# Will this change to a Trainium2 kernel pass its check?

The kernel runs 3 model parts in a row (t5enc, olmod, granited) on the 8 cores of one Trainium2 chip. It is written with Tile and Bass and kept as a source tree under src/, which a build step joins into one file. The check builds it, runs it in the instruction-level simulator with the race detector on, and compares the outputs with a reference. The source before the change passes.

## The change

~~~diff
--- a/src/common/handover.py
+++ b/src/common/handover.py
@@ -2,13 +2,10 @@
 from src.common.types import I32, OWN
 def columns_to_rows(exchange, rows, mine):
     exchange.gather(rows[:], mine[: rows.shape[0], :])
-def add_rows(nc, banks, rows, moves, start=False):
-    chunks = banks[0].shape[1]
-    for c in range(chunks):
-        for h, bank in enumerate(banks):
-            half = rows[:, 1024 * h + c : 1024 * (h + 1) : chunks]
-            kw = dict(start=start and c == 0, stop=False, skip_group_check=True)
-            nc.tensor.matmul(bank[64 * h : 64 * (h + 1), c, :], half, moves, **kw)
+def open_columns(nc, banks, columns, ident):
+    for h, bank in enumerate(banks):
+        own = slice(64 * h, 64 * (h + 1))
+        nc.tensor.matmul(bank[own], ident[:, own], columns, start=True, stop=False, skip_group_check=True)
 def add_halves(nc, out, banks, halves, moves):
     n, chunks = moves.shape[1], banks[0].shape[1]
     for a in range(0, chunks, chunks // 2):
--- a/src/granited/stages.py
+++ b/src/granited/stages.py
@@ -19,9 +19,10 @@
     return k.sb("xt_in", [P, KCH, BATCH], BF16), k.mask
 def while_scattered(k):
     k.first_wkv = join_kv(k, k.w["wk", 0], k.w["wv", 0])
+    key_blocks(k, k.w["kc", 0], ALL_BLOCKS[1::2], "first")
     zero_backgrounds(k, ("qx", [BATCH * 32 + 32]), ("ptx", [4, 16 * 32 + 32]))
 def while_gathered(k):
-    key_blocks(k, k.w["kc", 0], ALL_BLOCKS, "first")
+    key_blocks(k, k.w["kc", 0], ALL_BLOCKS[::2], "first")
 def open_layers(k):
     k.landing = {}
     for name, shape in (("mg", [CORES, 2 * BATCH]), ("xm", [KCH, BATCH]), ("hg", [2, KCH * BATCH]), ("xa", [KCH, BATCH])):
--- a/src/olmod/config.py
+++ b/src/olmod/config.py
@@ -20,7 +20,7 @@
 NR = NG // NT
 NEG = -(2.0**100)
 AHEAD = 2
-WARM_B = 12
+WARM_B, WARM_D = 12, 5
 def input_shard_spec():
     cols, own, cache = (None, EVERY), (EVERY,), (None, EVERY, None, None)
     return {
--- a/src/olmod/oproj.py
+++ b/src/olmod/oproj.py
@@ -28,13 +28,13 @@
     k.r_a = k.sb("r_a", [B, 1], F32)
     inverse_rms(k, k.r_a[:], ss[:])
     nc.vector.tensor_copy(k.a_all[:], values(k.b_all))
-    k.diag = k.sb("diag", [B, B], BF16)
-    nc.vector.tensor_scalar(k.diag[:], k.ident_f[:B, :B], k.r_a[:], None, ALU.mult)
+    diag = k.sb("diag", [B, B], BF16)
+    nc.vector.tensor_scalar(diag[:], k.ident_f[:B, :B], k.r_a[:], None, ALU.mult)
     k.x1t = k.sb("x1t", [P, DC, B], BF16)
     for half in range(2):
         part = range(DC // 2 * half, DC // 2 * (half + 1))
         for i, cols in enumerate(columns(rows, DC, part)):
-            accumulate(nc, k.ps_x1[half][:, i, :], [(cols, k.diag[:])], start=False, skip_group_check=True)
+            accumulate(nc, k.ps_x1[half][:, i, :], [(cols, diag[:])], start=False, skip_group_check=True)
         copier(nc, half)[1](k.x1t[:, part.start : part.stop, :], k.ps_x1[half][:])
 def first_residual_rows(k):
     k.nc.gpsimd.memset(k.x1n[32:64], 0.0)
--- a/src/olmod/output.py
+++ b/src/olmod/output.py
@@ -1,11 +1,10 @@
-from src.common.handover import add_halves, add_rows
+from src.common.handover import add_halves, open_columns
 from src.common.types import ALU, BF16, F32, P
 from src.olmod.config import B, DC, NL
 from src.olmod.rows import ROWS2, inverse_rms, sum_squares, values
-def open_columns(k, n):
+def open_residual(k, n):
     k.ps_x2 = [k.ps("x2", [P, DC, n], F32) for _ in range(2)]
-    add_rows(k.nc, k.ps_x2, k.x, k.const["ident"][:B, :n], start=True)
-    add_rows(k.nc, k.ps_x2, k.a_all[:].rearrange("b r n -> b (r n)"), k.diag[:, :n])
+    open_columns(k.nc, [ps[:] for ps in k.ps_x2], k.x1t[:, :, :n], k.const["ident"])
 def second_residual(k, xt, mask):
     nc, n = k.nc, mask.shape[1]
     parts = k.sb("ss_parts", [ROWS2, 1], F32)
--- a/src/olmod/stages.py
+++ b/src/olmod/stages.py
@@ -4,11 +4,11 @@
 from src.olmod.attention import (
     denominators, keys_transpose, mix_to_rows, open_scores, scores, softmax, transpose_weights, weighted_values,
 )
-from src.olmod.config import AHEAD, B, DC, FH, HC, NG, NL, NR, NT, WARM_B
+from src.olmod.config import AHEAD, B, DC, FH, HC, NG, NL, NR, NT, WARM_B, WARM_D
 from src.olmod.consts import build_gains, build_rotation
 from src.olmod.mlp import down, finish_down, gate_up, silu_product, sum_partials, transpose_hidden
 from src.olmod.oproj import first_residual, first_residual_rows, output_projection, residual_on_pe
-from src.olmod.output import open_columns, second_residual
+from src.olmod.output import open_residual, second_residual
 from src.olmod.qkv import project_qk, project_v, rotate_qk, row_scales, transpose_x
 from src.olmod.rows import ROW, ROWS2
 def alloc_x(k):
@@ -95,14 +95,15 @@
     first_residual_rows(k)
     ex.settle(k.ss_mine, k.a_mine, k.b_mine, k.z_mine)
     xt, mask = hand_over()
-    open_columns(k, mask.shape[1])
-    idle("settle", "weights")
+    open_residual(k, mask.shape[1])
+    idle("settle", "first keys")
     k.d_mine = k.sb("d_mine", [B, ROW], F32)
     packed = sum_partials(k)
     place = lambda rank, half: halves(k.d_all, n, 64 * (rank // 4))(half)[:, rank % 4, :]
     ex.gather_pairs(k.d_all, halves(k.d_mine, n), place, rows=n)
     ex.close()
-    idle("keys")
+    idle("more keys")
+    warm_pe(k, WARM_D, k.zeros, ring="tp")
     second_residual(k, xt, mask)
     return xt, packed
 
--- a/src/schedule.py
+++ b/src/schedule.py
@@ -51,8 +51,8 @@
         "constants": lambda: granited.prepare(gran),
         "rotations": lambda: granited_consts.build_rotations(gran),
         "settle": lambda: t5enc_output.settle_outputs(enc),
-        "weights": lambda: granited.while_scattered(gran),
-        "keys": lambda: granited.while_gathered(gran),
+        "first keys": lambda: granited.while_scattered(gran),
+        "more keys": lambda: granited.while_gathered(gran),
     }
 def encoder_parts(enc):
     t5enc_output.alloc_outputs(enc)
~~~

## Review

The diff moves the x2 residual onto k.x1t, splits key_blocks between two idle slots and adds warm_pe with ring "tp" in src/olmod/stages.py. This read of that file around the hunk asks in what order open_residual, the idle parts, warm_pe and second_residual stand, and what the other warm_pe call passes.

~~~text
$ cat -n src/olmod/stages.py | sed -n '50,112p'
50	            scores(k, g // NT - 1, kt)
51	    row_scales(k)
52	    scores(k, NR - 1, kt)
53	    k.loads.take(2)
54	    softmax(k)
55	    idle("part 3")
56	    transpose_weights(k)
57	    for g in range(NG):
58	        weighted_values(k, g)
59	        if g == 3:
60	            denominators(k)
61	        if g - AHEAD in (NT - 1, 2 * NT - 1):
62	            k.loads.take()
63	    mix_to_rows(k)
64	    k.exchange.gather_rows(k.a_all, k.a_mine, B)
65	def feed_forward(k, idle):
66	    ex = k.exchange
67	    build_gains(k)
68	    idle("small loads", "part 4", "part 5")
69	    k.loads.take(2)
70	    idle("first loads")
71	    output_projection(k)
72	    ex.gather_rows(k.b_all, k.b_mine, B)
73	    residual_on_pe(k)
74	    warm_pe(k, WARM_B, k.zeros, ring="tp")
75	    first_residual(k)
76	    idle("constants")
77	    k.nc.scalar.preload_act_table_set("silu_and_others")
78	    gate_up(k, 0, range(DC))
79	    silu_product(k, 0)
80	    idle("rotations")
81	    gate_up(k, 1, range(DC // 2))
82	    transpose_hidden(k, 0)
83	    gate_up(k, 1, range(DC // 2, DC))
84	    silu_product(k, 1)
85	    k.nc.scalar.preload_act_table_set("natural_log_exp_and_others")
86	    down(k, range(3))
87	    transpose_hidden(k, 1)
88	    down(k, range(3, FH))
89	    k.z_mine = k.sb("z_mine", [B, CORES * NL], BF16)
90	    finish_down(k)
91	def finish(k, idle, hand_over):
92	    ex, n = k.exchange, B // 2
93	    part = lambda peer, half: halves(k.z_mine, n)(half)[:, NL * peer : NL * (peer + 1)]
94	    ex.pairs(k.z_all, part, lambda rank, half: halves(k.z_all, n)(half)[:, rank, :], rows=n)
95	    first_residual_rows(k)
96	    ex.settle(k.ss_mine, k.a_mine, k.b_mine, k.z_mine)
97	    xt, mask = hand_over()
98	    open_columns(k, mask.shape[1])
99	    idle("settle", "weights")
100	    k.d_mine = k.sb("d_mine", [B, ROW], F32)
101	    packed = sum_partials(k)
102	    place = lambda rank, half: halves(k.d_all, n, 64 * (rank // 4))(half)[:, rank % 4, :]
103	    ex.gather_pairs(k.d_all, halves(k.d_mine, n), place, rows=n)
104	    ex.close()
105	    idle("keys")
106	    second_residual(k, xt, mask)
107	    return xt, packed
~~~

The lines show feed_forward ending before finish, with open_columns (open_residual in the diff) directly after hand_over, "settle" and "weights" before sum_partials, and the other warm_pe with WARM_B and ring "tp" at line 74. The diff's output.py hunk builds ps_x2 there, so this read asks how second_residual uses ps_x2, n, and the banks.

~~~text
$ cat -n src/olmod/output.py | sed -n '1,50p'
1	from src.common.handover import add_halves, add_rows
2	from src.common.types import ALU, BF16, F32, P
3	from src.olmod.config import B, DC, NL
4	from src.olmod.rows import ROWS2, inverse_rms, sum_squares, values
5	def open_columns(k, n):
6	    k.ps_x2 = [k.ps("x2", [P, DC, n], F32) for _ in range(2)]
7	    add_rows(k.nc, k.ps_x2, k.x, k.const["ident"][:B, :n], start=True)
8	    add_rows(k.nc, k.ps_x2, k.a_all[:].rearrange("b r n -> b (r n)"), k.diag[:, :n])
9	def second_residual(k, xt, mask):
10	    nc, n = k.nc, mask.shape[1]
11	    parts = k.sb("ss_parts", [ROWS2, 1], F32)
12	    sum_squares(k, parts[:], k.d_all)
13	    halves = [parts[64 * h : 64 * h + B] for h in range(2)]
14	    for h in range(2):
15	        nc.vector.tensor_tensor(k.ss_m[64 * h : 64 * h + B], *halves, ALU.add)
16	    inverse_rms(k, k.ss_m[:], k.ss_m[:])
17	    rows = k.sb("y_rows", [64 + n, 4, NL], BF16)
18	    nc.vector.tensor_copy(rows[:], values(k.d_all)[: 64 + n])
19	    moves = k.sb("y_moves", [64 + n, n], BF16)
20	    nc.vector.tensor_scalar(moves[:], mask[: 64 + n], k.ss_m[: 64 + n], None, ALU.mult)
21	    add_halves(nc, xt, k.ps_x2, rows[:].rearrange("p r n -> p (r n)"), moves)
22	    nc.vector.scalar_tensor_tensor(k.res[:ROWS2], values(k.d_all), k.ss_m[:], k.x1n[:ROWS2], ALU.mult, ALU.add)
23	def store(k, queue):
24	    for n in range(2):
25	        rows = k.res[64 * n : 64 * n + B].rearrange("b r n -> b (r n)")
26	        queue.dma_start(out=k.out[:, 1024 * n : 1024 * (n + 1)], in_=rows)
~~~

From the names the diff changes or adds a reader for, this grep over the whole of src/ asks where x1t, x2, zeros, warm_pe, the "tp" ring, diag, add_rows, open_columns and key_blocks are allocated, defined and used, so that each lifetime and each bank can be traced.

~~~text
$ grep -rnE 'x1t|ps_x2|"x2"|\.zeros|warm_pe|"tp"|\bdiag\b|add_rows|open_columns|key_blocks|"first"|ALL_BLOCKS|"zeros"' src
src/olmod/stages.py:2:from src.common.matmul import warm_pe
src/olmod/stages.py:11:from src.olmod.output import open_columns, second_residual
src/olmod/stages.py:74:    warm_pe(k, WARM_B, k.zeros, ring="tp")
src/olmod/stages.py:98:    open_columns(k, mask.shape[1])
src/olmod/output.py:1:from src.common.handover import add_halves, add_rows
src/olmod/output.py:5:def open_columns(k, n):
src/olmod/output.py:6:    k.ps_x2 = [k.ps("x2", [P, DC, n], F32) for _ in range(2)]
src/olmod/output.py:7:    add_rows(k.nc, k.ps_x2, k.x, k.const["ident"][:B, :n], start=True)
src/olmod/output.py:8:    add_rows(k.nc, k.ps_x2, k.a_all[:].rearrange("b r n -> b (r n)"), k.diag[:, :n])
src/olmod/output.py:21:    add_halves(nc, xt, k.ps_x2, rows[:].rearrange("p r n -> p (r n)"), moves)
src/olmod/mlp.py:13:    steps = [[(k.x1t[:, c, :], w[c][:, cols]) for w in (k.wg, k.wu)] for c in chunks]
src/olmod/mlp.py:19:    tp = k.ps("tp", [P, FH, B], BF16)
src/olmod/consts.py:9:    k.zeros = filled(k, "zeros", [P, 512], BF16, 0.0)
src/olmod/plan.py:30:    "x1t": place(N.at, 1536),
src/olmod/plan.py:41:        "zeros": 1024, "ident_f": 512, "ones_f": 512, "row_b": 1536, "row_g": 1024, "kt_new": 3072, "v_new": 3072,
src/olmod/plan.py:50:        "nb": 32, "sums": 32, "den": 32, "diag_den": 384, "rden": 384, "mixt": 192, "ss_a": 32, "r_a": 32, "diag": 96, "y_moves": 64,
src/olmod/plan.py:55:    "tp": (7, 5, 6),
src/olmod/plan.py:58:    "x2": (0, 1),
src/olmod/attention.py:11:        ps = k.ps("tp", [P, n, P], BF16)
src/olmod/attention.py:49:        ps = k.ps("tp", [P, j1 - j0, PAIRS], BF16)
src/olmod/attention.py:57:    diag = k.sb("diag_den", [P, PAIRS], F32)
src/olmod/attention.py:58:    scale_rows(nc, diag[:], k.perm_f[:].rearrange("p s t i -> p (s t i)"), den[:])
src/olmod/attention.py:60:    sum_partitions(nc, ps[:], [diag[:]], k.ones_f[:])
src/olmod/attention.py:74:    ps = k.ps("tp", [B, HL, HD], BF16)
src/olmod/qkv.py:9:    ps = k.ps("tp", [P, DC, B], BF16)
src/olmod/qkv.py:41:    ps_v = k.ps("tp", [B, NL], F32)
src/olmod/qkv.py:50:    ps_t = k.ps("tp", [P, 2, B], F32)
src/olmod/oproj.py:11:        ps = k.ps("tp", [P, DC // 2, B], BF16)
src/olmod/oproj.py:31:    k.diag = k.sb("diag", [B, B], BF16)
src/olmod/oproj.py:32:    nc.vector.tensor_scalar(k.diag[:], k.ident_f[:B, :B], k.r_a[:], None, ALU.mult)
src/olmod/oproj.py:33:    k.x1t = k.sb("x1t", [P, DC, B], BF16)
src/olmod/oproj.py:37:            accumulate(nc, k.ps_x1[half][:, i, :], [(cols, k.diag[:])], start=False, skip_group_check=True)
src/olmod/oproj.py:38:        copier(nc, half)[1](k.x1t[:, part.start : part.stop, :], k.ps_x1[half][:])
src/common/handover.py:5:def add_rows(nc, banks, rows, moves, start=False):
src/common/matmul.py:13:def warm_pe(k, n, of, behind=None, ring="warm"):
src/granited/stages.py:6:from src.granited.keys import ALL_BLOCKS, join_kv, key_blocks
src/granited/stages.py:24:    key_blocks(k, k.w["kc", 0], ALL_BLOCKS, "first")
src/granited/stages.py:55:            key_blocks(k, w["kc", l + 1], ALL_BLOCKS[:2])
src/granited/stages.py:61:            key_blocks(k, w["kc", l + 1], ALL_BLOCKS[2:])
src/granited/norm.py:11:    full = k.sb("diag", [P, BATCH], F32)
(47 lines in all)
~~~

The grep shows x1t placed at plan.py:30, zeros at 41, the tp banks (7, 5, 6) at 55 and x2 on (0, 1) at 58, but its list was cut at 40 of 47 lines; output.py shows ps_x2 read by add_halves. Which bytes do zeros and x1t occupy?

~~~text
$ cat -n src/olmod/plan.py | sed -n '1,75p'
1	from src.common.arena import pack, place, places
2	from src.common.spans import A, B, C, D, E, F, G, H, I, J, K, L, M, N, O, Q, S
3	from src.olmod.config import AHEAD, NG
4	PAGE = 4096
5	def _pages(span):
6	    return [span.at + PAGE * g for g in range(span.size // PAGE)]
7	_KEYS = _pages(L) + _pages(K) + _pages(D)
8	_VALUES = [G.at, M.at + 8192] + _KEYS[:-AHEAD]
9	assert len(_KEYS) == len(_VALUES) == NG
10	PLACES = {
11	    "wqkv": places(8192, I.at, N.at, M.at),
12	    "k": places(PAGE, *_KEYS),
13	    "v": places(PAGE, *_VALUES),
14	    "kt": place(F.at, PAGE, 6),
15	    "wo": place(I.at, 8192),
16	    "z_mine": place(I.at + PAGE, PAGE),
17	    "gate": places(8192, F.at, F.at + 16384, L.at, K.at),
18	    "up": places(8192, F.at + 8192, M.at, L.at + 8192, K.at + 8192),
19	    "down": place(A.at, 8192, 3),
20	    "down_f": place(B.at, PAGE, 2),
21	    "x1n": place(B.at + 2 * PAGE, PAGE),
22	    "res": place(B.at + 3 * PAGE, 2048),
23	    "y_rows": place(B.at + 3 * PAGE + 2048, 2048),
24	    "sg": place(B.at + 4 * PAGE, PAGE),
25	    "xn": place(J.at, PAGE),
26	    "gains": place(S.end - 1024, 1024),
27	    "d_mine": place(E.at + 3072, 544),
28	    "e": place(N.at, 4352),
29	    "et": place(N.at + 4352, 3264),
30	    "x1t": place(N.at, 1536),
31	    "mt_all": place(N.at + 1536, 1536),
32	    "junk": place(N.at + 3072, 256, 2),
33	    "hidt": place(N.at + 3584, 384, 2),
34	}
35	PLACES |= pack(
36	    [C.whole], {"a_all": 4096, "b_all": 4160, "z_all": 4096, "d_all": 2080, "a_mine": 512, "b_mine": 544, "ss_m": 32}
37	)
38	PLACES |= pack(
39	    [(J.at + PAGE, J.end), Q.whole, H.whole],
40	    {
41	        "zeros": 1024, "ident_f": 512, "ones_f": 512, "row_b": 1536, "row_g": 1024, "kt_new": 3072, "v_new": 3072,
42	        "mask_b": 1280, "qm": 768, "rot": 512, "perm": 192, "cols": 32,
43	    },
44	)
45	PLACES |= pack([(E.at + 3072 + 544, E.end)], {"perm_f": 384, "mask_a": 64, "eps": 32})
46	PLACES |= pack(
47	    [(O.at, O.at + 3072), (S.at, S.end - 1024)],
48	    {
49	        "xt": 1536, "sq": 384, "ss_mine": 384, "ss_all": 384, "qkg": 768, "vn": 512, "ss_row": 32, "ss_junk": 384, "scales": 32, "mx": 32, "m": 32,
50	        "nb": 32, "sums": 32, "den": 32, "diag_den": 384, "rden": 384, "mixt": 192, "ss_a": 32, "r_a": 32, "diag": 96, "y_moves": 64,
51	        "ss_parts": 32, "hid": (1024, 2),
52	    },
53	)
54	BANKS = {
55	    "tp": (7, 5, 6),
56	    "b": (0, 1, 2, 3, 4),
57	    "sum": (2, 3),
58	    "x2": (0, 1),
59	}
~~~

The cut grep list points to the definition of warm_pe at src/common/matmul.py:13, and the diff adds a call with WARM_D and ring "tp". Which tile does it write and read, from which ring, and with which shape and dtype?

~~~text
$ cat -n src/common/matmul.py | sed -n '1,45p'
1	from src.common.types import F32, P
2	def accumulate(nc, acc, pairs, start=True, stop=True, **kw):
3	    pairs = list(pairs)
4	    for i, (a, b) in enumerate(pairs):
5	        last = nc.tensor.matmul(acc, a, b, start=start and i == 0, stop=stop and i == len(pairs) - 1, **kw)
6	    return last
7	def side_by_side(nc, accs, operands, start=True, stop=True, **kw):
8	    operands = list(operands)
9	    for i, step in enumerate(operands):
10	        for acc, (a, b) in zip(accs, step, strict=True):
11	            last = nc.tensor.matmul(acc, a, b, start=start and i == 0, stop=stop and i == len(operands) - 1, **kw)
12	    return last
13	def warm_pe(k, n, of, behind=None, ring="warm"):
14	    if not n:
15	        return
16	    ps = k.ps(ring, [P, 512], F32)
17	    if behind is not None:
18	        k.nc.tensor.matmul(ps[:, :8], of[: behind.shape[0], :P], behind, start=True, stop=True)
19	    for _ in range(n):
20	        k.nc.tensor.matmul(ps[:], of[:, :P], of[:], start=True, stop=True)
21	class Fillers:
22	    def __init__(self):
23	        self.queue = []
24	    def add(self, chunks):
25	        self.queue.extend(chunks)
26	    def run(self, budget):
27	        while self.queue and budget > 0.2:
28	            cost, emit = self.queue.pop(0)
29	            emit()
30	            budget -= cost
31	    def drain(self):
32	        self.run(1e9)
33	        assert not self.queue
~~~

warm_pe writes a [P, 512] tile in the "tp" ring and reads k.zeros, packed from J.at + PAGE by olmod plan.py:38-44; x1t lies at N.at and x2 on banks 0, 1. The granited stages in the idle slots may share these spans and banks. Which granited tiles lie on J, N, and which banks?

~~~text
$ cat -n src/granited/plan.py | sed -n '1,75p'
1	from src.common.arena import pack, place, places
2	from src.common.spans import A, B, C, D, E, F, G, H, I, J, K, L, M, N, O, Q, S
3	from src.granited.config import BATCH, KT_PITCH
4	PLACES = {
5	    "kc": places(8192, D.at, I.at),
6	    "wq": places(8192, K.at + 16384, K.at),
7	    "wo": places(8192, K.at + 8192, B.at + 8192),
8	    "wk": place(G.at, 2048),
9	    "wv": place(G.at + 2048, 2048),
10	    "vc": place(G.at + 4096, 8192),
11	    "wkv": place(M.at + 8192, 4096),
12	    "gains": place(H.end - 192, 192),
13	    "gain_g_a": place(H.end - 1216, 1024),
14	    "own_half": place(H.end - 1280, 64),
15	    "angles_wide": place(H.end - 1792, 512),
16	    "angles": place(H.end - 1920, 128),
17	    "wgu": places(16384, L.at, F.at, A.at, A.at + 16384),
18	    "wd": places(8192, F.at + 16384, M.at, C.at, C.at + 8192),
19	}
20	assert A.end == B.at
21	PLACES |= pack([(N.at, O.end)], {"mg": (1024, 2), "xm": (1024, 2), "hg": (2048, 2), "xa": (1024, 2), "out": 4096})
22	PLACES |= pack(
23	    [Q.whole, (B.at + 16384, B.end)],
24	    {
25	        "kt": 2 * BATCH * KT_PITCH, "rot_q0": 256, "rot_q1": 256, "rot_k": 256, "mask": 64, "ones_d": 256, "eps": 32,
26	        "keep": 256, "swap": 256, "cos_sin": 32, "rot_full": 256, "rep_m": 256, "xt_in": 1024, "x_own": 512,
27	    },
28	)
29	PLACES |= pack(
30	    [J.whole, S.whole, E.whole, (H.at, H.end - 1280)],
31	    {
32	        "ptx": 4352, "gain_g_m": 1024, "xr": (256, 2), "qx": 2112, "xg": 1024, "qkv": 192, "vrep": 256, "p": 512, "vxp": 256,
33	        "mixn": 128, "hz": 512, "th": 512, "zu": 512, "hid": 256, "last": 128, "mix_send": (256, 2), "x_send": (128, 2),
34	        "h_send": (256, 2), "fin": 512, "diag": (128, 2), "dsum": (32, 2), "hi": (64, 2), "lo": (64, 2), "root": (128, 2),
35	        "rstd": (128, 2), "bias": (32, 2), "sums": (32, 2), "pn": (32, 2), "tot": (32, 2), "rinv": (32, 2), "pr": (32, 2), "hr": (32, 2),
36	    },
37	)
38	BANKS = {
39	    "s": (0,),
40	    "kt": (2, 3),
41	    "first": (5, 6),
42	    "mm": (4, 5, 6),
43	    "small": (7,),
44	}
~~~

The diff's hunks of granited/stages.py, olmod/stages.py and schedule.py name while_scattered and while_gathered, hand_over, and prepare. This read asks which tiles they create and what zero_backgrounds writes.

~~~text
$ cat -n src/granited/stages.py | sed -n '1,66p'
1	from src.common.handover import select_half
2	from src.common.types import ACT, BF16, CORES, D, P
3	from src.granited.attention import new_values, project, rotate, scores, softmax, transpose_weights, weighted_values
4	from src.granited.config import BATCH, KCH, LAYERS
5	from src.granited.consts import build_constants, build_patterns, gain_tile, zero_backgrounds
6	from src.granited.keys import ALL_BLOCKS, join_kv, key_blocks
7	from src.granited.mlp import down, gather_hidden, hidden
8	from src.granited.norm import scaled_input
9	from src.granited.oproj import gather_mix, project_out
10	from src.granited.residual import add_and_gather, finish, own_slice, transpose_own
11	def prepare(k):
12	    build_constants(k)
13	    build_patterns(k)
14	    zero_backgrounds(k, ("rot_q0", [P]), ("rot_q1", [P]), ("rot_k", [P]))
15	    k.first_gain = gain_tile(k, "g_a", 0)
16	    k.own_half = k.sb("own_half", [64 + BATCH, BATCH], BF16)
17	    select_half(k.nc, k.own_half[:], k.const["ident"], k.program.index())
18	def input_tile(k):
19	    return k.sb("xt_in", [P, KCH, BATCH], BF16), k.mask
20	def while_scattered(k):
21	    k.first_wkv = join_kv(k, k.w["wk", 0], k.w["wv", 0])
22	    zero_backgrounds(k, ("qx", [BATCH * 32 + 32]), ("ptx", [4, 16 * 32 + 32]))
23	def while_gathered(k):
24	    key_blocks(k, k.w["kc", 0], ALL_BLOCKS, "first")
25	def open_layers(k):
26	    k.landing = {}
27	    for name, shape in (("mg", [CORES, 2 * BATCH]), ("xm", [KCH, BATCH]), ("hg", [2, KCH * BATCH]), ("xa", [KCH, BATCH])):
28	        for l in range(2):
29	            k.landing[name, l] = k.sb(name, [P, *shape], BF16)
30	    k.landing["out", 0] = k.sb("out", [BATCH, D], BF16)
31	    k.exchange.open(list(k.landing.values()), sends=4 * LAYERS)
32	def run(k, xt, halves):
33	    w, xr = k.w, None
34	    own = own_slice(k, halves)
35	    for l in range(LAYERS):
36	        gain = gain_tile(k, "g_a", l) if l else k.first_gain
37	        wkv = join_kv(k, w["wk", l], w["wv", l]) if l else k.first_wkv
38	        mg, xm, hg = (k.landing[name, l % 2] for name in ("mg", "xm", "hg"))
39	        xg, parts = scaled_input(k, xt, gain, BATCH)
40	        qkv, r = project(k, xg, parts, w["wq", l], wkv)
41	        rotate(k, qkv, r)
42	        s = scores(k)
43	        vx = new_values(k, qkv, r)
44	        p, pn, sums = softmax(k, s)
45	        transpose_weights(k, p)
46	        gather_mix(k, weighted_values(k, w["vc", l], pn, sums, vx), mg)
47	        if l == 0:
48	            xr = transpose_own(k, own)
49	        gain = gain_tile(k, "g_m", l)
50	        ps, last = project_out(k, mg, w["wo", l])
51	        k.loads.batch(last)
52	        xr = add_and_gather(k, ps, xr, xm)
53	        gather_hidden(k, hidden(k, xm, gain, [w["wgu", l, half] for half in range(2)]), hg)
54	        if l + 1 < LAYERS:
55	            key_blocks(k, w["kc", l + 1], ALL_BLOCKS[:2])
56	        ps, last = down(k, hg, [w["wd", l, a] for a in range(2)])
57	        k.loads.batch(last)
58	        if l + 1 < LAYERS:
59	            xt = k.landing["xa", l % 2]
60	            xr = add_and_gather(k, ps, xr, xt)
61	            key_blocks(k, w["kc", l + 1], ALL_BLOCKS[2:])
62	        else:
63	            finish(k, ps, xr)
64	    k.exchange.close()
~~~

Granited plan.py:29-32 packs ptx, 4352 bytes, first from J.whole; olmod zeros starts at J.at + PAGE if packed in order; while_scattered (stages.py:22) writes ptx before warm_pe. The landing mg and olmod x1t both name N.at. Does pack place in dict order, at which alignment?

~~~text
$ cat -n src/common/arena.py | sed -n '1,60p'
1	import math
2	from dataclasses import dataclass
3	import concourse.bass as bass
4	from src.common.spans import SHARED
5	from src.common.types import P, size_of
6	BANK_BYTES = 2048
7	BANKS = 8
8	@dataclass(frozen=True)
9	class Place:
10	    slots: tuple
11	    size: int
12	def place(at, size, slots=1):
13	    return Place(tuple(at + i * size for i in range(slots)), size)
14	def places(size, *at):
15	    return Place(at, size)
16	def pack(spans, sizes):
17	    spans, out = [list(s) for s in spans], {}
18	    for name, size in sizes.items():
19	        size, slots = size if isinstance(size, tuple) else (size, 1)
20	        size = -(-size // 32) * 32
21	        span = next((s for s in spans if s[1] - s[0] >= size * slots), None)
22	        assert span, f"no room for {name} ({size} x {slots}): {spans}"
23	        out[name] = place(span[0], size, slots)
24	        span[0] += size * slots
25	    return out
26	class Arena:
27	    def __init__(self, tc, stack):
28	        self.sbuf = stack.enter_context(tc.tile_pool(name="arena", bufs=1))
29	        self.psum = stack.enter_context(tc.tile_pool(name="banks", bufs=1, space=bass.MemoryType.PSUM))
30	        self.made = 0
31	    def _label(self, name):
32	        self.made += 1
33	        return f"{name}_{self.made}"
34	    def sbuf_tile(self, name, shape, dtype, at):
35	        label = self._label(name)
36	        return self.sbuf.tile(shape, dtype, name=label, tag=label, offset=at)
37	    def psum_tile(self, name, shape, dtype, bank):
38	        label = self._label(name)
39	        return self.psum.tile(shape, dtype, name=label, tag=label, offset=bank * BANK_BYTES)
40	class Plan:
41	    def __init__(self, prefix, places, banks):
42	        self.prefix, self.places, self.banks, self.turn = prefix, places, banks, {}
43	        for name, p in places.items():
44	            assert all(at % 32 == 0 and 0 <= at and at + p.size <= SHARED.at for at in p.slots), (prefix, name, p)
45	    def take(self, kind, name, slot, n):
46	        if slot is None:
47	            slot = self.turn[kind, name] = (self.turn.get((kind, name), -1) + 1) % n
48	        return slot % n
49	    def sb(self, arena, name, shape, dtype, slot=None, skip=0):
50	        where = self.places[name]
51	        size = math.prod(shape[1:]) * size_of(dtype)
52	        assert shape[0] <= P and skip + size <= where.size, f"{self.prefix}.{name}: {skip} + {size} bytes in {where}"
53	        at = where.slots[self.take("sb", name, slot, len(where.slots))] + skip
54	        return arena.sbuf_tile(f"{self.prefix}_{name}", shape, dtype, at)
55	    def ps(self, arena, name, shape, dtype, slot=None):
56	        ring = self.banks[name]
57	        size = math.prod(shape[1:]) * size_of(dtype)
58	        bank = ring[self.take("ps", name, slot, len(ring))]
59	        assert bank * BANK_BYTES + size <= BANKS * BANK_BYTES, f"{self.prefix}.{name}: bank {bank} + {size} bytes"
60	        return arena.psum_tile(f"{self.prefix}_ps_{name}", shape, dtype, bank)
~~~

The hunk of src/schedule.py lists some of the idle parts, and finish takes a hand_over whose body has not been read; open_layers claims mg at N.at where x1t lies. When do hand_over and open_layers run relative to open_residual and the idle part "more keys"?

~~~text
$ cat -n src/schedule.py | sed -n '22,100p'
22	    program = Program(tc, stack)
23	    enc = Layer(program, "t5enc", t5enc_plan.PLACES, t5enc_plan.BANKS, ins, outs[0], lanes=10)
24	    olmo = Layer(program, "olmod", olmod_plan.PLACES, olmod_plan.BANKS, ins, outs[1])
25	    gran = Layer(program, "granited", granited_plan.PLACES, granited_plan.BANKS, ins, outs[2])
26	    enc.loads, olmo.loads, gran.loads = t5enc_inputs.load_list(enc), olmod_inputs.load_list(olmo), granited_inputs.load_list(gran)
27	    stack.enter_context(tc.manual_schedule())
28	    build_shared(program)
29	    t5enc.start(enc)
30	    t5enc.open_attention(enc)
31	    t5enc.attend(enc)
32	    part = encoder_parts(enc)
33	    first_loads = lambda: olmo.loads.until("k", behind=enc.last_mm)
34	    olmod.alloc_x(olmo)
35	    t5enc.feed_forward(enc, [olmo.xn, olmo.ss_all], first_loads, lambda: first_rows(enc, olmo, part))
36	    late = idle_work(enc, gran, part)
37	    idle = lambda *names: [late.pop(name)() for name in names]
38	    encoder_to_olmo(enc, olmo, part)
39	    olmod.attend(olmo, idle)
40	    olmod.feed_forward(olmo, idle)
41	    xt = olmo_to_granite(olmo, gran, idle)
42	    gran.loads.beside = t5enc_output.store_outputs(enc, enc.nc.sync)
43	    granited.run(gran, xt, olmo.res)
44	    assert not late, list(late)
45	    for layer in (enc, olmo, gran):
46	        layer.loads.close()
47	def idle_work(enc, gran, part):
48	    return {f"part {n}": part for n in range(TH, TT)} | {
49	        "small loads": lambda: granited_inputs.load_small(gran),
50	        "first loads": lambda: gran.loads.take(START),
51	        "constants": lambda: granited.prepare(gran),
52	        "rotations": lambda: granited_consts.build_rotations(gran),
53	        "settle": lambda: t5enc_output.settle_outputs(enc),
54	        "weights": lambda: granited.while_scattered(gran),
55	        "keys": lambda: granited.while_gathered(gran),
56	    }
57	def encoder_parts(enc):
58	    t5enc_output.alloc_outputs(enc)
59	    parts = iter(range(len(DOWN_PARTS)))
60	    def part(send=True):
61	        n = next(parts)
62	        t5enc_output.down_part(enc, n)
63	        if send:
64	            t5enc_output.send_output(enc, n)
65	        return enc.yown[n]
66	    return part
67	def first_rows(enc, olmo, part):
68	    columns_to_rows(enc.exchange, olmo.xn, part(send=False))
69	    olmod_inputs.load_rows(olmo)
70	    olmod_consts.build_constants(olmo)
71	    olmod_consts.build_attention_constants(olmo)
72	def encoder_to_olmo(enc, olmo, part):
73	    olmo.loads.until("v")
74	    for _ in range(1, TH):
75	        part(send=False)
76	    olmo.loads.take(AHEAD + 2)
77	    olmod_consts.build_late_constants(olmo)
78	    enc.nc.scalar.preload_act_table_set("natural_log_exp_and_others")
79	    olmod.project(olmo)
80	    enc.exchange.close()
81	    olmod.alloc_landing(olmo)
82	    t5enc_output.open_outputs(enc, olmo.landing)
83	    for n in range(TH):
84	        t5enc_output.send_output(enc, n)
85	    olmod.alloc_sends(olmo)
86	def olmo_to_granite(olmo, gran, idle):
87	    xt, packed = olmod.finish(olmo, idle, lambda: granited.input_tile(gran))
88	    gran.nc.scalar.preload_act_table(ACT.Sqrt)
89	    gran.loads.take(GATHERED, behind=packed)
90	    granited.open_layers(gran)
91	    olmod_output.store(olmo, olmo.nc.sync)
92	    return xt
~~~

pack places in dict order, and olmo_to_granite calls open_layers after finish, so mg follows open_residual; arena.py:36 gives each tile a fresh tag and a fixed offset. For the ptx and zeros overlap in the granited and olmod plans, how long is span J, and does zero_backgrounds allocate its tiles itself?

~~~text
$ grep -rnE 'zero_backgrounds|sb\(name|\bJ\b|class Span|Span\(|SIZES|sizes|background\b|backgrounds|SHARED' src
src/olmod/plan.py:2:from src.common.spans import A, B, C, D, E, F, G, H, I, J, K, L, M, N, O, Q, S
src/olmod/plan.py:25:    "xn": place(J.at, PAGE),
src/olmod/plan.py:39:    [(J.at + PAGE, J.end), Q.whole, H.whole],
src/common/spans.py:3:class Span:
src/common/spans.py:16:    return Span(at, size)
src/common/spans.py:26:J = _span(6144)
src/common/spans.py:34:SHARED = _span(512)
src/common/arena.py:4:from src.common.spans import SHARED
src/common/arena.py:16:def pack(spans, sizes):
src/common/arena.py:18:    for name, size in sizes.items():
src/common/arena.py:44:            assert all(at % 32 == 0 and 0 <= at and at + p.size <= SHARED.at for at in p.slots), (prefix, name, p)
src/common/consts.py:1:from src.common.spans import SHARED
src/common/consts.py:6:    t = k.sb(name, shape, dtype)
src/common/consts.py:11:    ones = arena.sbuf_tile("ones", [P, P], BF16, SHARED.at)
src/common/consts.py:13:    ident = arena.sbuf_tile("ident", [P, P], BF16, SHARED.at + 256)
src/granited/stages.py:5:from src.granited.consts import build_constants, build_patterns, gain_tile, zero_backgrounds
src/granited/stages.py:14:    zero_backgrounds(k, ("rot_q0", [P]), ("rot_q1", [P]), ("rot_k", [P]))
src/granited/stages.py:22:    zero_backgrounds(k, ("qx", [BATCH * 32 + 32]), ("ptx", [4, 16 * 32 + 32]))
src/granited/stages.py:29:            k.landing[name, l] = k.sb(name, [P, *shape], BF16)
src/granited/norm.py:27:    root, r = (k.sb(name, [P, ms.shape[1]], F32) for name in ("root", "rstd"))
src/granited/mlp.py:23:    hz, th, zu = (k.sb(name, [P, P], F32) for name in ("hz", "th", "zu"))
src/granited/consts.py:17:def zero_backgrounds(k, *shapes):
src/granited/consts.py:19:        t = k.sb(name, [P, *shape], BF16)
src/granited/plan.py:2:from src.common.spans import A, B, C, D, E, F, G, H, I, J, K, L, M, N, O, Q, S
src/granited/plan.py:30:    [J.whole, S.whole, E.whole, (H.at, H.end - 1280)],
src/granited/attention.py:52:    bias, sums, pn = (k.sb(name, [P, 1], F32) for name in ("bias", "sums", "pn"))
src/granited/attention.py:72:    tot, rinv, pr = (k.sb(name, [P, 1], F32) for name in ("tot", "rinv", "pr"))
src/t5enc/norm.py:29:    hi, lo = (k.sb(name, [P, n], BF16, slot=slot) for name in ("hi", "lo"))
src/t5enc/inputs.py:23:        t = k.sb(name.replace("_", ""), [P, b - a, DC], BF16, skip=2 * DC * a)
src/t5enc/plan.py:2:from src.common.spans import A, B, C, D, E, F, G, H, I, J, K, M, N, O, Q, S
src/t5enc/plan.py:6:assert J.end == K.at == _MIX + 54272
src/t5enc/ffn.py:16:    scratch = [k.sb(name, [P, HALF], F32)[:] for name in ("ge", "gs", "us")]
~~~

spans.py:26 gives J 6144 bytes, so zeros is J.at+4096 to J.at+5120 and ptx J.at to J.at+4352, sharing 256 bytes; consts.py:19 allocates ptx through k.sb. The later warm_pe reads zeros. What do the library docs say of a tile used after another takes its bytes?

~~~text
$ grep -rnE 'overlap|released|stale|after release|use.after|deadlock|reclaim|overwritten|another tile' docs
(library or docs, not printed)
~~~

The docs lines at docs/SKILL.md:167 pointed to manual_schedule and pool.tile with an offset but did not show the rule for a stale tile. Does the library's source say whether a read of zeros after ptx takes its bytes is a stale read or a wait cycle?

~~~text
$ grep -rnE 'manual_schedule|[Oo]verlap.*(tile|offset)|(tile|offset).*[Oo]verlap|after.*(its|was|been) releas|later tile|use.after|same bytes|newer tile' lib/concourse
(library or docs, not printed)
~~~

The library grep did not show the rule for a tile read after another is placed on its bytes, so that point stays open. The lines do show zeros and ptx sharing J.at+4096 to J.at+4352, with ptx allocated before the added warm_pe. Does the check refuse this as a cycle of tile waits, or report a bad read?

## Verdict

1. The change opens x2 from x1t, moves half of the first key blocks before sum_partials, and adds warm_pe on k.zeros after "more keys".
2. x1t (olmod plan.py:30, N.at) shares bytes with mg (granited plan.py:21), but schedule.py:90 opens mg after finish has returned, and open_residual stands before that. Closed against mg; a writer of other tiles at N was not traced.
3. The added warm_pe takes a tp bank, 7, 5 or 6 (olmod plan.py:55); "first" uses 5 and 6 (granited plan.py:41). The copies that free those banks were not read. The early kt write in Q and the changed rounding of the residual also stay open; all three are likely harmless.
4. Heaviest risk: span J is 6144 bytes (spans.py:26). pack fills in order (arena.py:18-24), so zeros is J.at+4096 to J.at+5120 (olmod plan.py:39-41) and ptx is J.at to J.at+4352 (granited plan.py:30-32). They share 256 bytes. Before, the zeros reader seen in finish's file was stages.py:74, ahead of ptx.
5. Now while_scattered (granited stages.py:22, consts.py:19) allocates ptx in "first keys", and the new warm_pe reads zeros afterwards (matmul.py:20). ptx must wait until zeros is free, while the last reader of zeros stands later in the manual order. The scheduler likely finds a cycle. A bad read is the alternative, as the rule was not seen in the library.

Forecast: deadlock.

## The check

~~~text
tile_stack_t5enc_olmod_granited.py: 49 modules, 2341 lines
E   concourse.bass_interp.DeadlockException: Deadlock detected!
E   Tile granited_ptx_573_5113 (needed by I-5114, InstActivation from src/granited/consts.py:21) is waiting for a slot of tag 'granited_ptx_573' (without tag= or offset=, a tile's tag is its name) of pool 'arena' (bufs=1); live tiles on the bytes of that tag's free slots: olmod_zeros_357_2119.
E   If tiles on the same bytes must be live at the same time, give one of them other bytes, for example with offset= or a larger ring window.
Core 0 deadlocked waiting for tile slot granited_ptx_573_5113 (space=SB, bytes=557056, tag=Some("granited_ptx_573_arena_95")) in I-5114
(cores stuck: [0]; every core's waits and its program are in check.log)
1 failed
~~~

## Finding the cause

The message names ptx from src/granited/consts.py:21 waiting for olmod_zeros, which the added warm_pe keeps live. ident_f and ones_f fill the 1024 bytes after zeros in the olmod pack, so exchanging them with zeros could clear ptx. Where in src/olmod are ident_f, ones_f and the other zeros neighbours read?

~~~text
$ grep -rnE 'ident_f|ones_f|k\.zeros|row_b|row_g|kt_new|v_new|mask_b|k\.qm\b|k\.rot\b|k\.perm\b|k\.cols' src/olmod
src/olmod/stages.py:18:    k.v_dram = k.nc.dram_tensor("v_new_rows", [B, NL], BF16)
src/olmod/stages.py:74:    warm_pe(k, WARM_B, k.zeros, ring="tp")
src/olmod/stages.py:106:    warm_pe(k, WARM_D, k.zeros, ring="tp")
src/olmod/inputs.py:24:    k.row_b = k.sb("row_b", [1, 6, P], BF16)
src/olmod/inputs.py:25:    k.row_g = k.sb("row_g", [1, 2, NL], BF16)
src/olmod/inputs.py:28:        moves += [Load(k.row_b, k.ins[name][:, :], part=k.row_b[:, i, 64 * h : 64 * h + 64]) for h in range(2)]
src/olmod/inputs.py:30:        moves.append(Load(k.row_b, k.ins[name][:].rearrange("(o h e) -> o h e", o=1, h=HL), part=k.row_b[:, i : i + 2, :]))
src/olmod/inputs.py:31:    moves += [Load(k.row_g, row(k.ins[name]), part=k.row_g[:, i, :]) for i, name in enumerate(("g_a2", "g_m2"))]
src/olmod/consts.py:6:    k.ident_f = k.sb("ident_f", [P, P], F32)
src/olmod/consts.py:7:    nc.vector.tensor_copy(k.ident_f[:], k.const["ident"][:])
src/olmod/consts.py:8:    k.ones_f = filled(k, "ones_f", [P, P], F32, 1.0)
src/olmod/consts.py:9:    k.zeros = filled(k, "zeros", [P, 512], BF16, 0.0)
src/olmod/consts.py:15:    rows_to_all(nc, flat(ps), flat(k.row_g), k.const["ones"])
src/olmod/consts.py:20:    nc.vector.tensor_scalar(k.row_b[:, 1, 64:128], k.row_b[:, 1, 64:128], -1.0, None, ALU.mult)
src/olmod/consts.py:22:    rows_to_columns(nc, ps, [k.row_b[:, i, :] for i in range(6)], k.const["ones"][0:1, 0:1])
src/olmod/consts.py:26:    k.rot = k.sb("rot", [P, P], F32)
src/olmod/consts.py:27:    swaps = [(slice(lo, lo + 64), k.ident_f[:, 64 - lo : 128 - lo]) for lo in (0, 64)]
src/olmod/consts.py:28:    rotation(nc, k.rot[:], k.ident_f[:], swaps, cols[:, 0:1], cols[:, 1:2])
src/olmod/consts.py:32:    k.kt_new = zeroed("kt_new", [P, NG, GP, SG])
src/olmod/consts.py:33:    k.qm = zeroed("qm", [P, NR, NT, 32])
src/olmod/consts.py:34:    k.v_new = zeroed("v_new", [P, NG, HD])
src/olmod/consts.py:42:    b = k.mask_b = filled(k, "mask_b", [P, 5, GP, SG], BF16, 1.0, nc.gpsimd)
src/olmod/consts.py:50:    by_row = k.ident_f[:].rearrange("p (t s i) -> p s t i", t=NT, s=4)[:, :NR]
src/olmod/consts.py:53:    k.perm = k.sb("perm", [P, NR, NT, GP], BF16)
src/olmod/consts.py:54:    k.nc.vector.tensor_copy(k.perm[:], k.perm_f[:])
src/olmod/plan.py:41:        "zeros": 1024, "ident_f": 512, "ones_f": 512, "row_b": 1536, "row_g": 1024, "kt_new": 3072, "v_new": 3072,
src/olmod/plan.py:42:        "mask_b": 1280, "qm": 768, "rot": 512, "perm": 192, "cols": 32,
src/olmod/attention.py:21:        b = k.mask_b[:, :4] if i < 4 else k.mask_b[:, 4:]
src/olmod/attention.py:26:        cols = lambda g: kt[g][:, 4 * i : 4 * i + 4, :] if i < 4 else k.kt_new[:, g]
src/olmod/attention.py:27:        step = [(k.qm[:, rnd, t, :], cols(NT * rnd + t)) for t in range(NT)]
src/olmod/attention.py:47:    perm = k.perm[:].rearrange("p s t i -> p (s t i)")
src/olmod/attention.py:60:    sum_partitions(nc, ps[:], [diag[:]], k.ones_f[:])
src/olmod/attention.py:67:    value = lambda j: k.vc[g][:, j * HD : (j + 1) * HD] if j < NJ else k.v_new[:, g, :]
src/olmod/qkv.py:30:    accumulate(nc, ps[:], [(k.rot[:], qkg[:])])
src/olmod/qkv.py:35:        nc.vector.tensor_copy(k.qm[:, s, :, GP * s : GP * (s + 1)].rearrange("p t (l h) -> p t l h", h=HL), q)
src/olmod/qkv.py:36:    new = k.kt_new[:].rearrange("p g i s -> p (g i) s")[:, :, 0].rearrange("p (b h) -> p b h", h=HL)
src/olmod/qkv.py:47:    nc.gpsimd.dma_start(out=k.v_new[0:P:SG, :, :], in_=src)
src/olmod/qkv.py:51:    sum_partitions(nc, ps_t[:].rearrange("p t b -> p (t b)"), [k.ss_all[:]], k.ones_f[:CORES, :])
src/olmod/oproj.py:32:    nc.vector.tensor_scalar(diag[:], k.ident_f[:B, :B], k.r_a[:], None, ALU.mult)
~~~

The message also leaves open whether more tile waits follow behind ptx. gain_g_m and xr come after ptx in the granited pack and would share bytes with a zeros placed at J.at+5120. Where in src/granited are gain_g_m, xr, qkv and dsum allocated, and where is kt?

~~~text
$ grep -rnE 'gain_tile|"g_m"|"xr"|"kt"|"qkv"|"dsum"|"ptx"|"qx"' src/granited
src/granited/stages.py:5:from src.granited.consts import build_constants, build_patterns, gain_tile, zero_backgrounds
src/granited/stages.py:15:    k.first_gain = gain_tile(k, "g_a", 0)
src/granited/stages.py:23:    zero_backgrounds(k, ("qx", [BATCH * 32 + 32]), ("ptx", [4, 16 * 32 + 32]))
src/granited/stages.py:37:        gain = gain_tile(k, "g_a", l) if l else k.first_gain
src/granited/stages.py:50:        gain = gain_tile(k, "g_m", l)
src/granited/norm.py:13:        row = k.sb("dsum", [P, 1], F32)
src/granited/inputs.py:42:    for i, name in enumerate(("g_a", "g_m")):
src/granited/consts.py:16:    k.kt = k.sb("kt", [P, BATCH, KT_PITCH], BF16)
src/granited/consts.py:47:def gain_tile(k, name, layer):
src/granited/consts.py:49:    row = layer + (LAYERS if name == "g_m" else 0)
src/granited/plan.py:25:        "kt": 2 * BATCH * KT_PITCH, "rot_q0": 256, "rot_q1": 256, "rot_k": 256, "mask": 64, "ones_d": 256, "eps": 32,
src/granited/plan.py:32:        "ptx": 4352, "gain_g_m": 1024, "xr": (256, 2), "qx": 2112, "xg": 1024, "qkv": 192, "vrep": 256, "p": 512, "vxp": 256,
src/granited/plan.py:34:        "h_send": (256, 2), "fin": 512, "diag": (128, 2), "dsum": (32, 2), "hi": (64, 2), "lo": (64, 2), "root": (128, 2),
src/granited/plan.py:40:    "kt": (2, 3),
src/granited/attention.py:20:    qkv = k.sb("qkv", [P, 3, BATCH], BF16)
src/granited/residual.py:16:    xr = k.sb("xr", [P, 2, BATCH], F32)
src/granited/residual.py:26:    new = k.sb("xr", [P, 2, BATCH], F32)
src/granited/keys.py:6:def key_blocks(k, kc, blocks, ring="kt"):
~~~

granited plan.py:41 gives "first" banks 5 and 6, and the change calls key_blocks twice with that ring where it was called once. Which tiles and banks does key_blocks take per block, and does either half rely on a state that the other call leaves?

~~~text
$ cat -n src/granited/keys.py | sed -n '1,50p'
1	from src.common.pipeline import Pipeline
2	from src.common.transpose import copier, transposes
3	from src.common.types import BF16, P
4	from src.granited.config import E, KCH
5	ALL_BLOCKS = [(t, h) for t in range(2) for h in range(2)]
6	def key_blocks(k, kc, blocks, ring="kt"):
7	    nc, kt = k.nc, k.kt
8	    copied = ["copied_dve", "copied_act"]
9	    banks = [k.ps(ring, [P, 8, P], BF16) for _ in range(min(2, len(blocks)))]
10	    out = []
11	    with Pipeline(k, "key_blocks") as pipe:
12	        pipe.done("turned", kc, k.const["ident"])
13	        for h in range(2):
14	            pipe.done(copied[h], kt, *banks)
15	        for i, (t, h) in enumerate(blocks):
16	            ps = banks[i % 2]
17	            if i >= 2:
18	                pipe.wait(nc.tensor, *out[i - 2])
19	            first = [2 * (8 * t + j) + h for j in range(8)]
20	            turned = transposes(nc, ps, [kc[:, P * s : P * s + P] for s in first], k.const["ident"])
21	            pipe.signal(turned, "turned")
22	            dst = kt[:, :, 64 * h : 64 * h + 64].rearrange("p b (q u) -> p b q u", q=4)[:, :, :, 8 * t : 8 * t + 8]
23	            engine, copy = copier(nc, h)
24	            pipe.wait(engine, "turned")
25	            out.append((copied[h], pipe.signal(copy(dst, ps[:].rearrange("p u (b q) -> p b q u", q=4)), copied[h])))
26	def join_kv(k, wk, wv):
27	    t = k.sb("wkv", [P, KCH, 2 * E], BF16)
28	    k.nc.scalar.copy(t[:, :, 0:E], wk[:])
29	    k.nc.gpsimd.tensor_copy(t[:, :, E:], wv[:])
30	    return t
~~~

ident_f is last read at oproj.py:32 and ones_f at attention.py:60, before ptx is allocated, and gain_g_m and xr come later, in run. keys.py:13-14 registers both copied events, though each half of ALL_BLOCKS split by two now has one h. What does Pipeline do with an event that has no signal?

~~~text
$ cat -n src/common/pipeline.py | sed -n '1,70p'
1	from contextlib import ExitStack
2	class Pipeline:
3	    def __init__(self, k, name):
4	        self.k, self.name = k, name
5	        self.counts, self.tiles, self.table = {}, {}, {}
6	        self.section = None
7	    def __enter__(self):
8	        self.stack = ExitStack()
9	        guard = self.k.tc.tile_critical(name=f"{self.k.name}_{self.name}", done=self.table)
10	        self.section = self.stack.enter_context(guard)
11	        return self
12	    def __exit__(self, kind, value, trace):
13	        if kind is None:
14	            for what, count in self.counts.items():
15	                self.table[(self.k.sem(what), count)] = self.tiles.get(what, [])
16	        return self.stack.__exit__(kind, value, trace)
17	    def signal(self, instruction, what):
18	        instruction.then_inc(self.k.sem(what), 1)
19	        self.counts[what] = self.counts.get(what, 0) + 1
20	        return self.counts[what]
21	    def wait(self, engine, what, count=None):
22	        engine.wait_ge(self.k.sem(what), self.counts[what] if count is None else count)
23	    def done(self, what, *tiles):
24	        self.tiles.setdefault(what, []).extend(tiles)
~~~

gain_tile, k.kt and the ptx fill all sit in granited consts.py, where the message names line 21. When are k.kt and the mask tile made, relative to the idle parts, and what engine fills ptx?

~~~text
$ cat -n src/granited/consts.py | sed -n '1,55p'
1	from src.common.consts import filled, rotation, rows_to_columns
2	from src.common.types import BF16, D, F32, P
3	from src.granited.config import BATCH, E, EPS, KCH, KT_PITCH, LAYERS
4	def build_constants(k):
5	    nc, ident = k.nc, k.const["ident"]
6	    k.mask = k.sb("mask", [P, BATCH], BF16)
7	    for q in range(4):
8	        rows = slice(32 * q, 32 * q + 32)
9	        nc.vector.tensor_copy(k.mask[rows, :], ident[rows, rows])
10	    k.ones_d = filled(k, "ones_d", [P, P], BF16, 1.0 / D)
11	    k.eps = filled(k, "eps", [P, 1], F32, EPS)
12	    k.rep_m = k.sb("rep_m", [P, 4, BATCH], BF16)
13	    nc.vector.tensor_copy(k.rep_m[:], k.mask[:].unsqueeze(1).to_broadcast([P, 4, BATCH]))
14	    k.wide = k.sb("angles_wide", [1, 2, 4, 32], BF16)
15	    nc.vector.tensor_copy(k.wide[:], k.angles[:].unsqueeze(2).to_broadcast([1, 2, 4, 32]))
16	    k.kt = k.sb("kt", [P, BATCH, KT_PITCH], BF16)
17	def zero_backgrounds(k, *shapes):
18	    for name, shape in shapes:
19	        t = k.sb(name, [P, *shape], BF16)
20	        setattr(k, name, t)
21	        k.nc.scalar.memzero(t[:])
22	def build_patterns(k):
23	    v, ident = k.nc.vector, k.const["ident"]
24	    keep = k.keep = k.sb("keep", [P, 2, E], BF16)
25	    for head in range(2):
26	        rows = slice(64 * head, 64 * head + 64)
27	        v.tensor_copy(keep[rows], ident[rows, rows].unsqueeze(1).to_broadcast([64, 2, E]))
28	    swap = k.swap = filled(k, "swap", [P, 2, 2, 32], BF16, 0.0)
29	    for q in range(4):
30	        rows = slice(32 * q, 32 * q + 32)
31	        v.tensor_copy(swap[rows, :, 1 - q % 2, :], ident[rows, rows].unsqueeze(1).to_broadcast([32, 2, 32]))
32	def build_rotations(k):
33	    v = k.nc.vector
34	    turn = k.ps("small", [P, 2], F32)
35	    rows_to_columns(k.nc, turn, [k.wide[:, i].rearrange("o q n -> o (q n)") for i in range(2)], k.const["ones"][0:1, 0:1])
36	    cs = k.sb("cos_sin", [P, 2], F32)
37	    v.tensor_scalar_mul(cs[:], turn[:], 0.125)
38	    for q in (1, 3):
39	        rows = slice(32 * q, 32 * q + 32)
40	        v.tensor_scalar_mul(cs[rows, 1:2], cs[rows, 1:2], -1.0)
41	    full = k.sb("rot_full", [P, P], BF16)
42	    swap = k.swap[:].rearrange("p a b c -> p (a b c)")
43	    rotation(k.nc, full[:], k.keep[:].rearrange("p a b -> p (a b)"), [(slice(0, P), swap)], cs[:, 0:1], cs[:, 1:2])
44	    v.tensor_copy(k.rot_q0[0:64], full[0:64])
45	    k.nc.scalar.copy(k.rot_q1[64:128], full[64:128])
46	    v.tensor_scalar_mul(k.rot_k[0:64], full[0:64], 8.0)
47	def gain_tile(k, name, layer):
48	    t = k.sb("gain_" + name, [P, KCH, BATCH], BF16)
49	    row = layer + (LAYERS if name == "g_m" else 0)
50	    k.nc.gpsimd.tensor_copy(t[:], k.gains[:, row, :].unsqueeze(2).to_broadcast([P, KCH, BATCH]))
51	    return t
~~~

The message counts one tile slot only, so later waits are not shown. handover.py is another changed file: open_columns writes 64 partitions per bank with start=True. Which banks, chunks and starts does add_halves then expect?

~~~text
$ cat -n src/common/handover.py | sed -n '1,40p'
1	import concourse.bass as bass
2	from src.common.types import I32, OWN
3	def columns_to_rows(exchange, rows, mine):
4	    exchange.gather(rows[:], mine[: rows.shape[0], :])
5	def open_columns(nc, banks, columns, ident):
6	    for h, bank in enumerate(banks):
7	        own = slice(64 * h, 64 * (h + 1))
8	        nc.tensor.matmul(bank[own], ident[:, own], columns, start=True, stop=False, skip_group_check=True)
9	def add_halves(nc, out, banks, halves, moves):
10	    n, chunks = moves.shape[1], banks[0].shape[1]
11	    for a in range(0, chunks, chunks // 2):
12	        part = slice(a, a + chunks // 2)
13	        for c in range(part.start, part.stop):
14	            for h, bank in enumerate(banks):
15	                rows = slice(64 * h, 64 * h + n)
16	                kw = dict(start=False, stop=True, skip_group_check=True)
17	                nc.tensor.matmul(bank[64 * h : 64 * (h + 1), c, :], halves[rows, c::chunks], moves[rows, :], **kw)
18	        nc.vector.tensor_copy(out[:64, part, :], banks[0][:64, part, :])
19	        nc.scalar.copy(out[64:, part, :], banks[1][64:, part, :])
20	def own_of_halves(nc, out, halves, pid):
21	    flat, n = halves[:].rearrange("p r n -> p (r n)"), out.shape[0]
22	    nc.gpsimd.tensor_copy(out.bitcast(I32), flat[:n, bass.ds((pid % 4) * OWN, OWN)].bitcast(I32))
23	def select_half(nc, out, ident, pid):
24	    rows, n = out.shape
25	    nc.gpsimd.tensor_copy(out, ident[:rows, bass.ds((pid // 4) * 64, n)])
26	def copy_own(nc, out, every, width, pid):
27	    nc.gpsimd.tensor_copy(out.bitcast(I32), every[:, bass.ds(pid * width, width)].bitcast(I32))
~~~

consts.py:16 makes kt in "constants", ahead of both halves, and Pipeline records only events that were signalled, so one h per call holds. open_columns now takes its values from x1t. Does oproj.py put x and the same scaled rows into x1t with the partition order of the old add_rows?

~~~text
$ cat -n src/olmod/oproj.py | sed -n '1,50p'
1	from src.common.matmul import accumulate, side_by_side
2	from src.common.transpose import columns, copier, transposes
3	from src.common.types import ALU, BF16, D, F32, P
4	from src.olmod.config import B, DC
5	from src.olmod.rows import column_halves, inverse_rms, pack_half, sum_squares, values
6	def output_projection(k):
7	    mt = k.sb("mt_all", [P, DC, B], BF16)
8	    rows = k.a_all[:].rearrange("b r n -> b (r n)")
9	    for half in range(2):
10	        part = range(DC // 2 * half, DC // 2 * (half + 1))
11	        ps = k.ps("tp", [P, DC // 2, B], BF16)
12	        transposes(k.nc, ps, columns(rows, DC, part), k.const["ident"])
13	        copier(k.nc, half)[1](mt[:, part.start : part.stop, :], ps[:])
14	    _, ps = column_halves(k)
15	    side_by_side(k.nc, ps, [[(mt[:, c, :], k.wo[:, c, P * n : P * (n + 1)]) for n in range(2)] for c in range(DC)])
16	    for n in range(2):
17	        pack_half(k, n, ps, k.gains[:, 0, :], k.b_mine)
18	def residual_on_pe(k):
19	    k.ps_x1 = [k.ps("b", [P, DC // 2, B], F32) for _ in range(2)]
20	    for c, cols in enumerate(columns(k.x, DC)):
21	        part = [(cols, k.const["ident"][:B, :B])]
22	        accumulate(k.nc, k.ps_x1[c // 8][:, c % 8, :], part, start=c % 8 == 0, stop=False, skip_group_check=True)
23	def first_residual(k):
24	    nc = k.nc
25	    rows = k.a_all[:].rearrange("b r n -> b (r n)")
26	    ss = k.sb("ss_a", [B, 1], F32)
27	    sum_squares(k, ss[:], k.b_all)
28	    k.r_a = k.sb("r_a", [B, 1], F32)
29	    inverse_rms(k, k.r_a[:], ss[:])
30	    nc.vector.tensor_copy(k.a_all[:], values(k.b_all))
31	    diag = k.sb("diag", [B, B], BF16)
32	    nc.vector.tensor_scalar(diag[:], k.ident_f[:B, :B], k.r_a[:], None, ALU.mult)
33	    k.x1t = k.sb("x1t", [P, DC, B], BF16)
34	    for half in range(2):
35	        part = range(DC // 2 * half, DC // 2 * (half + 1))
36	        for i, cols in enumerate(columns(rows, DC, part)):
37	            accumulate(nc, k.ps_x1[half][:, i, :], [(cols, diag[:])], start=False, skip_group_check=True)
38	        copier(nc, half)[1](k.x1t[:, part.start : part.stop, :], k.ps_x1[half][:])
39	def first_residual_rows(k):
40	    k.nc.gpsimd.memset(k.x1n[32:64], 0.0)
41	    for n in range(2):
42	        x = k.x[:, D // 2 * n : D // 2 * (n + 1)].rearrange("b (r n) -> b r n", r=4)
43	        y = values(k.b_all)[:, 4 * n : 4 * n + 4, :]
44	        k.nc.vector.scalar_tensor_tensor(k.x1n[64 * n : 64 * n + B], y, k.r_a[:], x, ALU.mult, ALU.add)
~~~

oproj.py:36 uses columns(rows, DC, part), and open_columns relies on the order it gives. The old add_rows took a stride of chunks within each 1024 columns. Where is columns defined, and which slice of the rows does it return?

~~~text
$ grep -rnE 'def columns|yield rows|rows\[:, [a-z]+ ?:|::chunks|for c in part' src
src/common/transpose.py:1:def columns(rows, n, which=None):
src/common/transpose.py:2:    return [rows[:, c::n] for c in (range(n) if which is None else which)]
src/common/handover.py:3:def columns_to_rows(exchange, rows, mine):
src/common/handover.py:17:                nc.tensor.matmul(bank[64 * h : 64 * (h + 1), c, :], halves[rows, c::chunks], moves[rows, :], **kw)
~~~

transpose.py:2 shows the stride rows[:, c::n], so partition 64 * h + j holds the column the old add_rows gave, and oproj.py:22 and 37 sum x with the scaled rows in ps_x1, which line 38 copies to x1t. Placing ident_f and ones_f ahead of zeros moves zeros clear of ptx. Does the changed kernel then build and pass?

The message names granited_ptx, filled at src/granited/consts.py:21, waiting for bytes on which olmod_zeros is live. olmod plan.py:39-41 puts zeros at J.at+4096 to J.at+5120; granited plan.py:30-32 puts ptx at J.at to J.at+4352, so they share 256 bytes. while_scattered allocates ptx in "first keys". The added warm_pe(k, WARM_D, k.zeros, ring="tp") at olmod stages.py:106 reads zeros later in the manual order, so ptx waits for a reader that stands behind it. That added line set it off: before, zeros was last read at stages.py:74. In the pack, ident_f and ones_f take 512 bytes each; put first, they move zeros to J.at+5120, and in src/olmod they are last read in attention and first_residual.

~~~diff
--- a/src/olmod/plan.py
+++ b/src/olmod/plan.py
@@ -38,7 +38,7 @@
 PLACES |= pack(
     [(J.at + PAGE, J.end), Q.whole, H.whole],
     {
-        "zeros": 1024, "ident_f": 512, "ones_f": 512, "row_b": 1536, "row_g": 1024, "kt_new": 3072, "v_new": 3072,
+        "ident_f": 512, "ones_f": 512, "zeros": 1024, "row_b": 1536, "row_g": 1024, "kt_new": 3072, "v_new": 3072,
         "mask_b": 1280, "qm": 768, "rot": 512, "perm": 192, "cols": 32,
     },
 )
~~~

The build likely completes, since ptx now meets ident_f, whose last reader in src/olmod is oproj.py:32, well before "first keys". The granited tiles on the new bytes of zeros, such as gain_g_m, are allocated in run, after warm_pe. The kernel likely passes on all 8 cores.

~~~text
tile_stack_t5enc_olmod_granited.py: 49 modules, 2341 lines
Relative error of output 0 in the simulator: 3.908e-03
Relative error of output 1 in the simulator: 6.238e-03
Relative error of output 2 in the simulator: 7.145e-03
1 passed
~~~

## Why

In src/olmod/plan.py the first pack order put zeros at J.at+4096 to J.at+5120, and src/granited/plan.py puts ptx at J.at to J.at+4352, so they shared 256 bytes. while_scattered allocates and fills ptx in "first keys", and the added warm_pe in src/olmod/stages.py reads zeros later in the written order. Tile's scheduler stopped the build with ptx waiting for a slot on whose bytes zeros was live; the message does not print what held that read behind ptx. The second run differs only in the pack order, which moved zeros to J.at+5120, and it passed with warm_pe kept. Here, ptx and zeros on shared bytes passed with the last read of zeros before ptx was allocated and deadlocked with a read after it, and on separate bytes that later read passed.

Read before the verdict: src/olmod/stages.py:50-112, src/olmod/output.py:1-50, src/olmod/plan.py:1-75, src/common/matmul.py:1-45, src/granited/plan.py:1-75, src/granited/stages.py:1-66, src/common/arena.py:1-60, src/schedule.py:22-100.
